# Will this change to a Trainium2 kernel pass its check?

The kernel runs 3 model parts in a row (falcon3, mt5d, qwen306) on the 8 cores of one Trainium2 chip. It is written with Tile and Bass and kept as a source tree under src/, which a build step joins into one file. The check builds it, runs it in the instruction-level simulator with the race detector on, and compares the outputs with a reference. The source before the change passes.

## The change

~~~diff
--- a/src/qwen306/cache.py
+++ b/src/qwen306/cache.py
@@ -21,9 +21,10 @@
     cos, sin = gains.of(env, "qwen306_cos"), gains.of(env, "qwen306_sin")
     nc.vector.tensor_scalar(sb["q_rot"][:], sb["q_rot"][:], sin, None, ALU.mult)
     nc.vector.scalar_tensor_tensor(sb["q_rope"][:], sb["ident32"][:], cos, sb["q_rot"][:], ALU.mult, ALU.add)
-def keys(env, bank):
+def keys(env, banks):
     nc, sb = env.nc, env.sb
     for b in range(c.B):
+        bank = banks[b % 2]
         yield f"loaded:q_kn{b // 4}"
         yield f"bank:{bank}"
         ps = env.ps.tile([128, c.ST, 128], BF16, bank, "kT")
@@ -36,6 +37,6 @@
         def empty():
             return copy(kT[:, b % 8, :], ps[:].rearrange("p s e -> p (s e)"))
         env.pipeline.run(engine, ps, [kn, sb["ident"]], [kT], fill, empty)
-        yield 4 * 0.07, 0.7
-    env.weaver.signal("keys")
+        yield 4 * 0.07, 0.7, "beside"
+    env.weaver.signal("keys", 0.7)
 
--- a/src/schedule.py
+++ b/src/schedule.py
@@ -33,7 +33,7 @@
     yield "sent:m0_s"
     yield "loaded:q_kn0"
     cache.rope_matrix(env)
-    yield from cache.keys(env, 2)
+    yield from cache.keys(env, (2, 5))
 def opens(env):
     yield "sent:m0_s"
     pairs = [("m0_w", "m_mixall0_w"), ("m1_s", "m_mixall1_s"), ("m1_w", "m_mixall1_w"), ("m2_s", "m_yall_s")]
@@ -76,10 +76,10 @@
         ("qwen306b", q_tasks.second_half(env, 6)),
         ("down_a1", ffn.down_part(env, a, 1, lambda env: env.weaver.signal("shares_a"))),
         ("down_b1", ffn.down_part(env, b, 1, lambda env: env.weaver.signal("shares_b"))),
+        ("keys", keys(env)),
         ("fold2", q_tasks.fold_gains(env, "sent:m0_w")),
         ("reduce_a", output.reduce(env, a)),
         ("memory", memory.task(env, 2, 5)),
-        ("keys", keys(env)),
         ("reduce_b", output.reduce(env, b)),
         ("store_a", output.store(env, a)),
         ("store_b", output.store(env, b)),
~~~

## Review

The diff moves the keys task earlier in the list of src/schedule.py, gives it banks 2 and 5 and tags its yields "beside". This read around both hunks asks which tasks stand before and after keys, and which of them name banks 2 or 5.

~~~text
$ cat -n src/schedule.py | sed -n '1,80p'
1	from src.common import consts, env as environment, exchange, gains
2	from src.falcon3 import config as f
3	from src.falcon3 import ffn, output
4	from src.falcon3 import plan as f_plan
5	from src.falcon3 import tasks as f_tasks
6	from src.mt5d import config as m
7	from src.mt5d import memory, prepare
8	from src.mt5d import plan as m_plan
9	from src.mt5d import tasks as m_tasks
10	from src.qwen306 import cache
11	from src.qwen306 import plan as q_plan
12	from src.qwen306 import tasks as q_tasks
13	URGENT = ("front", "project0", "hidden_a", "most", "rest", "short", "whole", "qwen306", "qwen306b")
14	DECLARED = ("f_mixall0", "f_mixall1", "f_xall0", "f_xall1")
15	def all_bufs():
16	    return consts.bufs() + gains.bufs() + f_plan.bufs() + m_plan.bufs() + q_plan.bufs()
17	def early(env):
18	    for b in m.BLOCKS.values():
19	        prepare.mask(env, b)
20	    cache.prepare(env)
21	def first_block(env):
22	    yield "hidden_a"
23	    parts = [((name, f"m_{name}all"), (f"got:{name}", f"m_{name}got")) for name, _ in m.PARTS]
24	    exchange.open(env, ("first", "m_firstall"), *parts[0], *parts[1], ("m0_s", "m_mixall0_s"))
25	    def send(env):
26	        m_tasks.send_first(env)
27	        m_tasks.send_part(env, 0)
28	    yield from ffn.down_part(env, f.BLOCKS[0], 0, send)
29	def second_block(env):
30	    yield from ffn.down_part(env, f.BLOCKS[1], 0, lambda env: m_tasks.send_part(env, 1))
31	    env.weaver.signal("sent:rest")
32	def keys(env):
33	    yield "sent:m0_s"
34	    yield "loaded:q_kn0"
35	    cache.rope_matrix(env)
36	    yield from cache.keys(env, 2)
37	def opens(env):
38	    yield "sent:m0_s"
39	    pairs = [("m0_w", "m_mixall0_w"), ("m1_s", "m_mixall1_s"), ("m1_w", "m_mixall1_w"), ("m2_s", "m_yall_s")]
40	    for b in f.BLOCKS:
41	        exchange.clear(env, f"f_y0all_{b.name}")
42	        pairs += [(f"y0s_{b.name}", f"f_yall_{b.name}"), (f"y0g_{b.name}", f"f_y0all_{b.name}")]
43	    exchange.open(env, *pairs)
44	    yield "sent:m1_s"
45	    exchange.open(env, ("q0", "q_recv0"), ("q1", "q_recv1"), ("m2_w", "m_yall_w"), ("m3_w", "m_y1all_w"))
46	def last_loads(env):
47	    for i, (event, arrived) in enumerate((("m2_s", "m_yall_s"), ("m1_w", "m_mixall1_w"))):
48	        yield event
49	        env.stream.wait_for(arrived)
50	        env.stream.open(f"burst{2 + i}")
51	def play(env):
52	    m_plan.window_loads(env)
53	    f_plan.loads(env)
54	    m_plan.loads(env)
55	    q_plan.loads(env)
56	    a, b = f.BLOCKS
57	    env.weaver.run([
58	        ("front", f_tasks.front(env, early)),
59	        ("opens", opens(env)),
60	        ("loads", last_loads(env)),
61	        ("spread", output.spread(env, (a, b), ("sent:m0_w", "sent:m1_s"))),
62	        ("fold", m_tasks.fold_gains(env, "sent:rest")),
63	        ("project0", f_tasks.project(env, 0)),
64	        ("hidden_a", ffn.hidden_part(env, a, 0)),
65	        ("project1", f_tasks.project(env, 1)),
66	        ("hidden_b", ffn.hidden_part(env, b, 0, grain=8)),
67	        ("hidden_a2", ffn.hidden_part(env, a, 1, grain=8)),
68	        ("hidden_b2", ffn.hidden_part(env, b, 1, grain=8)),
69	        ("down_a", first_block(env)),
70	        ("down_b", second_block(env)),
71	        ("most", m_tasks.add_part(env, 0, 5)),
72	        ("rest", m_tasks.add_part(env, 1, 5)),
73	        ("short", m_tasks.short(env, (6, 7, 6))),
74	        ("qwen306", q_tasks.chain(env, 6)),
75	        ("whole", m_tasks.block(env, m.BLOCKS["w"], (0, 3, 1))),
76	        ("qwen306b", q_tasks.second_half(env, 6)),
77	        ("down_a1", ffn.down_part(env, a, 1, lambda env: env.weaver.signal("shares_a"))),
78	        ("down_b1", ffn.down_part(env, b, 1, lambda env: env.weaver.signal("shares_b"))),
79	        ("fold2", q_tasks.fold_gains(env, "sent:m0_w")),
80	        ("reduce_a", output.reduce(env, a)),
~~~

The printed lines show keys now ahead of fold2, after down_b1, with memory taking banks 2 and 5 and whole taking (0, 3, 1). The diff of src/qwen306/cache.py touches the yields and the signal: what does keys write in the rest of that file, and under which events?

~~~text
$ cat -n src/qwen306/cache.py | sed -n '1,60p'
1	from concourse import mybir
2	from src.common import consts, gains
3	from src.common.arena import BF16
4	from src.common.pe import transpose
5	from src.qwen306 import config as c
6	ALU = mybir.AluOpType
7	def prepare(env):
8	    nc, sb = env.nc, env.sb
9	    rot = sb["q_rot"][:]
10	    consts.diagonal(nc, rot, 128, -1.0, ahead=-64)
11	    nc.gpsimd.affine_select(out=rot, in_=rot, pattern=[[-1, 128]], compare_op=ALU.not_equal, fill=1.0, base=64, channel_multiplier=1)
12	    nc.gpsimd.memset(sb["q_maskT"][:], 0.0)
13	    nc.gpsimd.affine_select(
14	        out=sb["q_maskT"][:], in_=sb["q_maskT"][:], pattern=[[-4, 4], [-1, 16], [0, 2]],
15	        compare_op=ALU.is_equal, fill=consts.OFF, base=0, channel_multiplier=1,
16	    )
17	    nc.gpsimd.memset(sb["q_qb"][:], 0.0)
18	    nc.gpsimd.memset(sb["q_qf"][:], 0.0)
19	def rope_matrix(env):
20	    nc, sb = env.nc, env.sb
21	    cos, sin = gains.of(env, "qwen306_cos"), gains.of(env, "qwen306_sin")
22	    nc.vector.tensor_scalar(sb["q_rot"][:], sb["q_rot"][:], sin, None, ALU.mult)
23	    nc.vector.scalar_tensor_tensor(sb["q_rope"][:], sb["ident32"][:], cos, sb["q_rot"][:], ALU.mult, ALU.add)
24	def keys(env, bank):
25	    nc, sb = env.nc, env.sb
26	    for b in range(c.B):
27	        yield f"loaded:q_kn{b // 4}"
28	        yield f"bank:{bank}"
29	        ps = env.ps.tile([128, c.ST, 128], BF16, bank, "kT")
30	        kn, kT = sb[f"q_kn{b // 4}"], sb[f"q_kT{b // 8}"]
31	        engine, copy = ((nc.vector, nc.vector.tensor_copy), (nc.scalar, nc.scalar.copy))[b % 2]
32	        def fill():
33	            for s in range(c.ST):
34	                last = transpose(env, ps[:, s, :], kn[:, b % 4, s, :])
35	            return last
36	        def empty():
37	            return copy(kT[:, b % 8, :], ps[:].rearrange("p s e -> p (s e)"))
38	        env.pipeline.run(engine, ps, [kn, sb["ident"]], [kT], fill, empty)
39	        yield 4 * 0.07, 0.7
40	    env.weaver.signal("keys")
~~~

The diff yields "bank:" events, a third element "beside" and a second argument to weaver.signal. This grep over src asks where the weaver is defined, who else uses "beside" and bank events, and who waits for "keys".

~~~text
$ grep -rnE 'beside|bank:|class .*Weaver|def signal|"keys"|q_kT|\bkT\b' src
src/schedule.py:82:        ("keys", keys(env)),
src/qwen306/plan.py:5:        Buf("q_kT0", [128, 8, c.PAST], BF16),
src/qwen306/plan.py:6:        Buf("q_kT1", [128, 8, c.PAST], BF16),
src/qwen306/attention.py:49:        nc.tensor.matmul(s[rows, 0 : c.PAST], lhsT=sb["q_qb"][:, b, :], rhs=sb[f"q_kT{b // 8}"][:, b % 8, :], start=b % 4 == 0, stop=b % 4 == 3)
src/qwen306/cache.py:28:        yield f"bank:{bank}"
src/qwen306/cache.py:29:        ps = env.ps.tile([128, c.ST, 128], BF16, bank, "kT")
src/qwen306/cache.py:30:        kn, kT = sb[f"q_kn{b // 4}"], sb[f"q_kT{b // 8}"]
src/qwen306/cache.py:37:            return copy(kT[:, b % 8, :], ps[:].rearrange("p s e -> p (s e)"))
src/qwen306/cache.py:38:        env.pipeline.run(engine, ps, [kn, sb["ident"]], [kT], fill, empty)
src/qwen306/cache.py:40:    env.weaver.signal("keys")
src/qwen306/tasks.py:28:    yield "keys"
src/common/weave.py:4:OPS = {"short": 0.22, "qwen306": 0.25, "qwen306b": 0.25, "whole": 0.45, "keys": 0.45, "reduce_a": 0.4, "reduce_b": 0.4}
src/common/weave.py:5:class Weaver:
src/common/weave.py:11:    def signal(self, name, delay=0.0):
src/common/weave.py:19:        if need is not None and need.startswith("bank:"):
src/common/weave.py:39:            if self.warm[0] <= self.now <= min(at - 0.5, self.warm[1]) and self.banks.get("bank:2", 0.0) <= self.now:
src/common/weave.py:81:            if held is not None and held.startswith("bank:"):
src/mt5d/memory.py:10:        yield f"bank:{bank}"
src/mt5d/memory.py:18:        yield 6 * 0.06, 0.9, "beside"
src/mt5d/memory.py:23:            yield f"bank:{bank}"
src/mt5d/memory.py:28:            yield cost(6, 320), 0.7, "beside"
src/mt5d/memory.py:32:        yield f"bank:{bank}"
src/mt5d/memory.py:37:        yield cost(6, c.HW), 0.5, "beside"
src/mt5d/attention.py:33:    yield cost(12, b.w) + cost(6, b.n), 0, "beside"
src/mt5d/attention.py:37:    yield cost(12, b.n), 0, "beside"
src/mt5d/attention.py:111:            yield cost(8, b.n), 0, "beside"
src/mt5d/ffn.py:47:    yield cost(2 * c.K, b.n), 0, "beside"
src/falcon3/output.py:18:        yield "bank:2"
src/falcon3/ffn.py:16:    yield "bank:2"
src/falcon3/tasks.py:46:    env.weaver.spawn(beside(env, acc))
src/falcon3/tasks.py:53:def beside(env, acc):
~~~

The grep gave the weaver in src/common/weave.py, with tests on banks at lines 19, 39 and 81, a reader of q_kT at src/qwen306/attention.py line 49 and a waiter on keys at src/qwen306/tasks.py line 28. This read asks whether the bank wait is a true lock and what the order of tasks and "beside" do.

~~~text
$ cat -n src/common/weave.py | sed -n '1,80p'
1	from src.common.pe import warm
2	PATIENCE = 1.3
3	OP = 0.3
4	OPS = {"short": 0.22, "qwen306": 0.25, "qwen306b": 0.25, "whole": 0.45, "keys": 0.45, "reduce_a": 0.4, "reduce_b": 0.4}
5	class Weaver:
6	    def __init__(self, env, order=None, known=None):
7	        self.known, self.met = known or {}, {}
8	        self.env, self.now, self.step, self.events, self.banks = env, 0.0, 0, {}, {}
9	        self.replay, self.order, self.log, self.born = order, [], [], 0
10	        self.free = {"vector": 0.0, "scalar": 0.0}
11	    def signal(self, name, delay=0.0):
12	        assert name not in self.events, name
13	        self.events[name] = None
14	        self._raised.append((name, delay))
15	    def spawn(self, generator):
16	        self._spawned.append(generator)
17	    def ready_at(self, task):
18	        at, need = task["at"], task["need"]
19	        if need is not None and need.startswith("bank:"):
20	            at = max(at, self.banks.get(need, 0.0))
21	        elif need is not None:
22	            when = self.events.get(need)
23	            at = float("inf") if when is None else max(at, when)
24	        return at
25	    def may_run(self, task, soon):
26	        pe = self.known.get((task["name"], task["steps"]), task["pe"])
27	        return task["name"] in self.urgent or self.now + pe <= soon + PATIENCE
28	    def new(self, name, generator):
29	        self.born += 1
30	        return dict(id=self.born, name=name, gen=generator, at=self.now, need=None, pe=0.0, steps=0)
31	    def choose(self, live):
32	        while True:
33	            soon = min((self.ready_at(t) for t in live if t["name"] in self.urgent), default=float("inf"))
34	            ready = [t for t in live if self.ready_at(t) <= self.now and self.may_run(t, soon)]
35	            if ready:
36	                return ready[0]
37	            at = min(self.ready_at(t) for t in live if self.ready_at(t) > self.now)
38	            assert at < float("inf"), f"tasks wait for ever: {[(t['name'], t['need']) for t in live]}"
39	            if self.warm[0] <= self.now <= min(at - 0.5, self.warm[1]) and self.banks.get("bank:2", 0.0) <= self.now:
40	                return None
41	            self.now = at
42	    def delay(self, task):
43	        if task["pe"] > 3.0:
44	            return 0.0
45	        late, op = 0.0, OPS.get(task["name"], OP)
46	        for engine, count in self.env.counts(self.step).items():
47	            start = max(self.now, self.free[engine])
48	            self.free[engine] = start + count * op
49	            late = max(late, start - self.now)
50	        return late
51	    def run(self, tasks, urgent, warm_times):
52	        self.urgent, self.warm = urgent, warm_times
53	        live = [self.new(name, gen) for name, gen in tasks]
54	        while live:
55	            if self.replay:
56	                task = next((t for t in live if t["id"] == self.replay[len(self.order)]), None)
57	            else:
58	                task = self.choose(live)
59	            self.order.append(task and task["id"])
60	            if task is None:
61	                warm(self.env, 1, 2)
62	                self.now += 0.45
63	                continue
64	            self.advance(live, task)
65	    def advance(self, live, task):
66	        held, task["need"], self._raised, self._spawned = task["need"], None, [], []
67	        self.step += 1
68	        self.env.begin(self.step)
69	        begun = self.now
70	        said = next(task["gen"], None)
71	        done = said is None
72	        said = said or (0.0, 0.0)
73	        if isinstance(said, str):
74	            task["need"] = said
75	        else:
76	            self.now += said[0]
77	            self.met[task["name"], task["steps"]] = task["pe"] = said[0]
78	            task["steps"] += 1
79	            through = self.now + said[1] + self.delay(task)
80	            task["at"] = self.now if len(said) > 2 else through
~~~

The lines of src/qwen306/cache.py call env.ps.tile with a bank, and env.pipeline.run with fill and empty. This grep asks where the pool ps and the pipeline are defined, and which lines take a tile from ps and with which bank.

~~~text
$ grep -rnE 'ps\.tile\(|class (Ps|Psum|Pipeline|Arena|Bank)|ps=|\.ps =|pipeline =|pool\.tile|psum' src
src/qwen306/attention.py:16:    ps = env.ps.tile([128, 512], F32, bank, "qkv")
src/qwen306/attention.py:27:    sums = env.ps.tile([128, 48], F32, bank + 1, "sums")
src/qwen306/attention.py:34:    turned = env.ps.tile([128, 48], F32, bank, "turned")
src/qwen306/attention.py:46:    s = env.ps.tile([128, 1024], F32, bank, "s")
src/qwen306/attention.py:60:    pt = env.ps.tile([128, 5, 128], BF16, bank, "pt")
src/qwen306/attention.py:68:    mix = env.ps.tile([128, 4, 16, 2], F32, bank + 1, "mix")
src/qwen306/cache.py:29:        ps = env.ps.tile([128, c.ST, 128], BF16, bank, "kT")
src/qwen306/blocks.py:15:    y = env.ps.tile([128, c.K, c.B], F32, bank, "y")
src/qwen306/blocks.py:34:    gu = env.ps.tile([128, 7, c.B], F32, bank, "gu")
src/qwen306/blocks.py:47:    y = env.ps.tile([128, c.K, c.B], F32, bank, "y")
src/qwen306/blocks.py:61:        rows = env.ps.tile([c.B, 4, 128], BF16, bank + 1 - i, "out")
src/common/arena.py:41:class Arena:
src/common/arena.py:47:            self.tiles[name] = self.pool.tile(b.shape, b.dtype, name=name, offset=b.offset)
src/common/arena.py:49:class Banks:
src/common/arena.py:54:        return self.pool.tile(list(shape), dtype, name=f"{name}_{self.count}", offset=bank * BANK)
src/common/gains.py:21:    ps = env.ps.tile([128, TOTAL], BF16, bank, "gains")
src/common/weave.py:30:        return dict(id=self.born, name=name, gen=generator, at=self.now, need=None, pe=0.0, steps=0)
src/common/env.py:13:        self.pipeline = Pipeline(self)
src/common/env.py:44:    with tc.tile_pool(name="arena", bufs=1) as sbuf, tc.psum_pool(name="banks", bufs=1) as psum:
src/common/env.py:46:        env = Env(tc, tc.nc, ins, outs, Arena(sbuf, plan), Banks(psum), sizes, order)
src/common/env.py:48:        with tc.collective(replica_groups=GROUPS, shared_outs=free, sems=sems) as cc:
src/common/exchange.py:62:    ps = env.ps.tile([rows, cols], F32, bank, name)
src/common/pe.py:14:    ps = env.ps.tile([128, 512], F32, bank, "warm")
src/common/pipeline.py:2:class Pipeline:
src/common/pipeline.py:7:    def run(self, engine, psum, reads, writes, fill, empty):
src/common/pipeline.py:11:        with self.env.tc.tile_critical(done={(full, 1): list(reads), (done, 1): [psum, *writes]}):
src/mt5d/memory.py:11:        ps = env.ps.tile([128, c.K, 128], BF16, bank, "memT")
src/mt5d/memory.py:24:            ps = env.ps.tile([128, 320], F32, bank, "kc")
src/mt5d/memory.py:33:        ps = env.ps.tile([128, c.HW], F32, bank, "vc")
src/mt5d/attention.py:14:    tile = env.ps.tile([128, 2 if b.sums else 3, n], F32, bank, name)
src/mt5d/attention.py:15:    sums = env.ps.tile([128, b.n], F32, b.sums, "norm")[:] if b.sums else tile[:, 2, :]
src/mt5d/attention.py:34:    k = env.ps.tile([128, 2, b.n], F32, banks[1], "k")
src/mt5d/attention.py:40:    pv = env.ps.tile([128, 2, c.HW], F32, banks[2], "v")
src/mt5d/attention.py:48:        tile = env.ps.tile([128, n], F32, banks[0], "s")
src/mt5d/attention.py:51:        views[0] = env.ps.tile([b.w, n], F32, banks[0], "s")
src/mt5d/attention.py:52:        views[1] = env.ps.tile([b.w, 2 * n], F32, banks[1], "s")
src/mt5d/attention.py:66:        pt = env.ps.tile([128, n, 128], BF16, banks[slot % 2], "pt")
src/mt5d/attention.py:76:    mix = env.ps.tile([128, 3, 128], F32, banks[2], "mix")
src/mt5d/attention.py:106:        y = env.ps.tile([128, hi - lo, b.n], F32, banks[j], "o")
src/mt5d/ffn.py:16:        part, sums = with_sums(env, b, banks[i], b.n, "gu") if i == 0 else (env.ps.tile([128, 2, b.n], F32, banks[i], "gu")[:], None)
(56 lines in all)
~~~

Line 80 of src/common/weave.py makes a "beside" task ready at once after its step; the shown lines end before bank holding. The grep placed PSUM tiles at bank offsets in src/common/arena.py. Given whole's banks (0, 3, 1), do the tiles of src/mt5d/attention.py stay inside one bank, and across which yields do they live?

~~~text
$ cat -n src/mt5d/attention.py | sed -n '8,87p'
8	from src.mt5d import config as c
9	ALU = mybir.AluOpType
10	ACT = mybir.ActivationFunctionType
11	def squares(env, b, x, tiles=slice(None)):
12	    env.nc.scalar.activation(env.sb[f"m_sq_{b.name}"][:, tiles, :], x, ACT.Square)
13	def with_sums(env, b, bank, n, name):
14	    tile = env.ps.tile([128, 2 if b.sums else 3, n], F32, bank, name)
15	    sums = env.ps.tile([128, b.n], F32, b.sums, "norm")[:] if b.sums else tile[:, 2, :]
16	    return tile[:, 0:2, :], sums
17	def inverse_rms(env, b, sums):
18	    inverse(env, env.sb[f"m_r_{b.name}"][:], sums, env.sb[f"m_sq_{b.name}"], c.K, c.D)
19	def query_groups(env, b, w, x, out):
20	    own = env.ds(env.half_pe * b.w, b.w) if b.split else slice(0, b.n)
21	    for m, at in enumerate(c.TILES):
22	        mm_group(env.nc, out[:, m, :], [(env.sb[w][:, k, at : at + 128], x[:, k, own]) for k in range(c.K)])
23	def take_queries(env, b, ps):
24	    own = env.ds(env.half_dve * b.w, b.w) if b.split else slice(0, b.n)
25	    row = env.sb[f"m_r_{b.name}"][:, own].unsqueeze(1).to_broadcast([128, 2, b.w])
26	    env.nc.vector.scalar_tensor_tensor(env.sb[f"m_q_{b.name}"][:, :, 0 : b.w], ps, c.SCALE, row, ALU.mult, ALU.mult)
27	def project_self(env, b, banks):
28	    nc, sb = env.nc, env.sb
29	    x, r = sb[b.x0], sb[f"m_r_{b.name}"]
30	    q, sums = with_sums(env, b, banks[0], b.w, "q")
31	    query_groups(env, b, "m_wq", x, q)
32	    inverse_rms(env, b, sums)
33	    yield cost(12, b.w) + cost(6, b.n), 0, "beside"
34	    k = env.ps.tile([128, 2, b.n], F32, banks[1], "k")
35	    for m, at in enumerate(c.TILES):
36	        mm_group(nc, k[:, m, :], [(sb["m_wk"][:, j, at : at + 128], x[:, j, :]) for j in range(c.K)])
37	    yield cost(12, b.n), 0, "beside"
38	    take_queries(env, b, q)
39	    nc.vector.tensor_tensor(sb[f"m_k_{b.name}"][:], k[:], r[:].unsqueeze(1).to_broadcast([128, 2, b.n]), ALU.mult)
40	    pv = env.ps.tile([128, 2, c.HW], F32, banks[2], "v")
41	    for i, (t, n) in enumerate(b.tiles):
42	        mm_group(nc, pv[0:n, i, :], [(x[:, j, t : t + n], sb["m_wv"][:, j, :]) for j in range(c.K)])
43	        nc.scalar.copy(sb[f"m_v_{b.name}"][0:n, i, :], pv[0:n, i, :])
44	    yield cost(6 * len(b.tiles), c.HW), 0.4
45	def scores(env, b, keys, n, banks):
46	    views = {}
47	    if b.slots == 1:
48	        tile = env.ps.tile([128, n], F32, banks[0], "s")
49	        views[0], starts, of = tile, (0, 0, 0), (0, 0, 0)
50	    else:
51	        views[0] = env.ps.tile([b.w, n], F32, banks[0], "s")
52	        views[1] = env.ps.tile([b.w, 2 * n], F32, banks[1], "s")
53	        starts, of = (0, 0, n), (0, 1, 1)
54	    for h, (tile, at) in enumerate(c.HEADS):
55	        _, row, rows = b.rows[h]
56	        q, lo, hi = env.sb[f"m_q_{b.name}"][at : at + 64, tile, 0:rows], starts[h], starts[h] + n
57	        cuts = [lo] + [x for x in (512, 1024) if lo < x < hi] + [hi]
58	        for x, y in zip(cuts, cuts[1:]):
59	            out = views[of[h]][row : row + rows, x:y]
60	            env.nc.tensor.matmul(out, lhsT=q, rhs=keys[at : at + 64, tile, x - lo : y - lo], start=True, stop=True)
61	    return [views[of[s]][:, starts[s] : starts[s] + n] for s in range(b.slots)]
62	def mixed(env, b, i, p, v, banks):
63	    nc, sb = env.nc, env.sb
64	    n, pts = len(v), [sb[f"m_pt_{b.name}{slot}"] for slot in range(b.slots)]
65	    for slot in range(b.slots):
66	        pt = env.ps.tile([128, n, 128], BF16, banks[slot % 2], "pt")
67	        engine, copy = ((nc.vector, nc.vector.tensor_copy), (nc.scalar, nc.scalar.copy))[slot % 2]
68	        def fill():
69	            for k in range(n):
70	                last = transpose(env, pt[:, k, 0 : b.width], p[slot][:, k * 128 : (k + 1) * 128], rows=b.width)
71	            return last
72	        def empty():
73	            return copy(pts[slot][:, 0:n, :], pt[:, :, 0 : b.width])
74	        env.pipeline.run(engine, pt, [p[slot], sb["ident"]], [pts[slot]], fill, empty)
75	    yield b.slots * (0.05 + 0.06 * n), 0.3 + 0.07 * n
76	    mix = env.ps.tile([128, 3, 128], F32, banks[2], "mix")
77	    for h, (tile, _) in enumerate(c.HEADS):
78	        if b.slots == 1 and h == 1:
79	            continue
80	        slot, row, rows = b.rows[h]
81	        cols = slice(0, 128) if b.slots == 1 and h == 0 else slice(row, row + rows)
82	        at = c.TILES[tile]
83	        pairs = [(v[k][:, at : at + 128], pts[slot][:, k, cols]) for k in range(n)]
84	        mm_group(nc, mix[:, h, 0 : cols.stop - cols.start], pairs)
85	    out = sb[f"m_mix{i}_{b.name}"]
86	    nc.vector.tensor_copy(out[0:64, 0, :], mix[0:64, 0, 0 : b.w])
87	    if b.slots == 1:
~~~

Lines 51-52 and 57 of src/mt5d/attention.py show score tiles of n and 2n columns cut at 512 and 1024, so tiles can leave one bank: a tile at whole's bank 3 likely reaches bank 5. The same file continues past line 87: does a yield stand between scores and the readers of the scores, and what n is passed?

~~~text
$ cat -n src/mt5d/attention.py | sed -n '87,150p'
87	    if b.slots == 1:
88	        nc.scalar.copy(out[64:128, 0, :], mix[64:128, 0, 64 : 64 + b.w])
89	        nc.vector.tensor_copy(out[64:128, 1, :], mix[64:128, 2, 0 : b.w])
90	    else:
91	        nc.vector.tensor_copy(out[64:128, :, :], mix[64:128, 1:3, 0 : b.w])
92	    exchange.gather(env, f"m{i}_{b.name}", out[:].rearrange("p m t -> p (m t)"))
93	    env.weaver.signal(f"m{i}_{b.name}", 5.0 if b.split else 4.0)
94	    env.weaver.signal(f"sent:m{i}_{b.name}")
95	    yield cost(3 * n, b.w), 0
96	def projected(env, b, i, w, x, out, gain, banks):
97	    nc, sb, row = env.nc, env.sb, gains.of(env, gain)
98	    yield f"m{i}_{b.name}"
99	    if i == 0:
100	        for arrived in (("m_mostgot", "m_restgot", "m_mixall0_s"), ("m_mixall1_s", "m_mixall0_w"))[b.split]:
101	            env.stream.wait_for(arrived)
102	        env.stream.open(f"burst{int(b.split)}")
103	    mix = sb[f"m_mixall{i}_{b.name}"][:].rearrange("p (g h) (m t) -> p g m h t", h=2, m=2)
104	    halves = 2 if b.split else 1
105	    for j, (lo, hi) in enumerate(b.groups):
106	        y = env.ps.tile([128, hi - lo, b.n], F32, banks[j], "o")
107	        for d in range(lo, hi):
108	            cols = slice(d * 128, (d + 1) * 128)
109	            target = y[:, d - lo, :].rearrange("p (h t) -> p h t", h=halves)
110	            mm_group(nc, target, [(sb[f"{w}{m}"][:, g, cols], mix[:, g, m, 0:halves]) for m in range(2) for g in range(c.G)])
111	            yield cost(8, b.n), 0, "beside"
112	        nc.vector.tensor_tensor(out[:, lo:hi, :], y[:], x[:, lo:hi, :], ALU.add)
113	        squares(env, b, out[:, lo:hi, :], tiles=slice(lo, hi))
114	        gained = row[:, lo:hi].unsqueeze(2).to_broadcast([128, hi - lo, b.n])
115	        nc.vector.tensor_tensor(sb[f"m_h_{b.name}"][:, lo:hi, :], out[:, lo:hi, :], gained, ALU.mult)
116	    yield 0, 0.5 + 0.003 * b.n
117	def self_attention(env, b, banks):
118	    sb, s_ = env.sb, b.name
119	    yield "folded:m_wv"
120	    yield from project_self(env, b, banks)
121	    parts = scores(env, b, sb[f"m_k_{s_}"], b.n, banks[:2])
122	    yield cost(3, b.n), 0.1
123	    neg, stat, mask = (sb[f"{name}_{s_}"] for name in ("m_neg", "m_stat", "m_mask"))
124	    p = [sb[f"m_ps_{s_}{i}"] for i in range(b.slots)]
125	    window = env.ds((1 - env.half_dve) * b.w, b.n) if b.split else slice(0, b.n)
126	    work = [(p[i][:, 0 : b.n], part, stat[:, i, :], neg[:, i, :]) for i, part in enumerate(parts)]
127	    yield from masked_softmax(env, work, mask[:, window], b.n, sb[f"m_r_{s_}"][0 : b.width, :])
128	    yield from mixed(env, b, 0, p, [sb[f"m_v_{s_}"][:, i, :] for i in range(len(b.tiles))], banks)
129	    yield "loaded:m_wo1"
130	    yield from projected(env, b, 0, "m_wo", sb[b.x0], sb[f"m_x1_{s_}"][:], "mt5d_g_c", banks)
131	def cross_attention(env, b, banks):
132	    sb, s_ = env.sb, b.name
133	    yield "loaded:m_wcq"
134	    q, sums = with_sums(env, b, banks[2], b.w, "q")
135	    query_groups(env, b, "m_wcq", sb[f"m_h_{s_}"], q)
136	    inverse_rms(env, b, sums)
137	    yield cost(12, b.w) + cost(6, b.n), 0.7
138	    take_queries(env, b, q)
139	    yield 0, 0.4
140	    yield "memory"
141	    parts = scores(env, b, sb["m_kc"], c.S, banks[:2])
142	    yield 1.0 + 0.2 * b.slots, 0.1
143	    stat, p = sb[f"m_stat_{s_}"], [sb[f"m_pc_{s_}{i}"] for i in range(b.slots)]
144	    yield from softmax(env, [(p[i][:], part, stat[:, 3 + i, :]) for i, part in enumerate(parts)], c.S)
145	    yield from mixed(env, b, 1, p, [sb["m_vc"][:, k, :] for k in range(c.SK)], banks)
146	    yield "loaded:m_wco1"
147	    yield from projected(env, b, 1, "m_wco", sb[f"m_x1_{s_}"], sb[f"m_x2_{s_}"][:], "mt5d_g_m", banks)
~~~

Lines 121-127 and 141-144 of src/mt5d/attention.py show yields between scores and softmax, and cross_attention waits for "memory" at line 140 before scores over c.S columns. The config named by its import line decides the span: what are c.S, n, w and slots in src/mt5d?

~~~text
$ grep -rnE 'BLOCKS|Block\(|slots|^ *S\b|SK\b|\bS, |\bB, |^B\b|^ST|PAST =|^PARTS|\bsums\b.*=|kn\{|q_kn|m_wck|loaded:m|memT|m_mem' src
src/schedule.py:18:    for b in m.BLOCKS.values():
src/schedule.py:28:    yield from ffn.down_part(env, f.BLOCKS[0], 0, send)
src/schedule.py:30:    yield from ffn.down_part(env, f.BLOCKS[1], 0, lambda env: m_tasks.send_part(env, 1))
src/schedule.py:34:    yield "loaded:q_kn0"
src/schedule.py:40:    for b in f.BLOCKS:
src/schedule.py:56:    a, b = f.BLOCKS
src/schedule.py:75:        ("whole", m_tasks.block(env, m.BLOCKS["w"], (0, 3, 1))),
src/qwen306/config.py:1:B, D, HEAD, FFN, PAST = 16, 1024, 128, 3072, 512
src/qwen306/config.py:6:ST = PAST // 128
src/qwen306/plan.py:13:        w += [Buf(f"q_kn{i}", [128, 4, c.ST, 128], BF16), Buf(f"q_v{i}", [128, 4, c.ST, 128], BF16)]
src/qwen306/plan.py:20:        Buf("q_maskT", [c.B, 128], BF16),
src/qwen306/plan.py:29:        Buf("q_vn", [c.B, 128], BF16),
src/qwen306/plan.py:31:        Buf("q_qb", [128, c.B, 32], BF16),
src/qwen306/plan.py:46:        Buf("q_out", [c.B, c.D], BF16),
src/qwen306/plan.py:52:        add(f"q_kn{i}", cache(ins["qwen306_k_past"])[:, i * 4 : i * 4 + 4], f"burst{i // 2}")
src/qwen306/attention.py:27:    sums = env.ps.tile([128, 48], F32, bank + 1, "sums")
src/qwen306/attention.py:28:    nc.tensor.matmul(sums[:], lhsT=sb["ones32"][:], rhs=sb["q_sq3"][:], start=True, stop=True)
src/qwen306/attention.py:54:    nc.tensor.matmul(new, lhsT=sb["q_maskT"][:], rhs=sb["ident"][0 : c.B, 0 : c.B], start=False, stop=True)
src/qwen306/attention.py:66:    nc.vector.tensor_copy(sb["q_pt"][0 : c.B, 4, :], pt[0 : c.B, 4, :])
src/qwen306/attention.py:69:    nc.tensor.matmul(mix[:].rearrange("p c b g -> p (c b g)"), lhsT=sb["q_vn"][:], rhs=sb["q_pt"][0 : c.B, 4, :], start=True, stop=False)
src/qwen306/cache.py:27:        yield f"loaded:q_kn{b // 4}"
src/qwen306/cache.py:30:        kn, kT = sb[f"q_kn{b // 4}"], sb[f"q_kT{b // 8}"]
src/qwen306/blocks.py:25:    total = sum8(env, sb["q_recv0"], 128, c.K * c.B, bank + 1, "qsum")
src/qwen306/blocks.py:58:    total = sum8(env, sb["q_recv1"], 128, c.K * c.B, bank, "qsum")
src/qwen306/blocks.py:61:        rows = env.ps.tile([c.B, 4, 128], BF16, bank + 1 - i, "out")
src/qwen306/tasks.py:27:    env.stream.note("q_wq", "q_wk", "q_wv", *(f"q_kn{i}" for i in range(4)))
src/mt5d/config.py:9:SK = S // 128
src/mt5d/config.py:14:        self.slots = 1 + rows[-1][0]
src/mt5d/config.py:15:        self.width = 128 if self.slots == 1 else w
src/mt5d/config.py:19:        self.sums = 4 if self.split else None
src/mt5d/config.py:21:PARTS = (("most", 128), ("rest", 64))
src/mt5d/config.py:22:BLOCKS = {
src/mt5d/config.py:23:    "s": Block("s", 16, 16, ((0, 0, 64), (0, 64, 32), (0, 96, 32)), "m_x0_s"),
src/mt5d/config.py:24:    "w": Block("w", 192, 96, ((0, 0, 96), (1, 0, 96), (2, 0, 96)), "m_x0_w"),
src/mt5d/plan.py:5:        Buf("m_mem0", [128, 3, c.D], BF16),
src/mt5d/plan.py:6:        Buf("m_mem1", [128, 2, c.D], BF16),
src/mt5d/plan.py:7:        Buf("m_memT", [128, c.K, c.S], BF16),
src/mt5d/plan.py:9:        Buf("m_vc", [128, c.SK, c.HW], BF16),
src/mt5d/plan.py:17:    out += [Buf(name, [128, c.K, c.HW], BF16) for name in ("m_wck", "m_wcv", "m_wq", "m_wk", "m_wv", "m_wcq")]
src/mt5d/plan.py:22:    for b in c.BLOCKS.values():
(85 lines in all)
~~~

src/mt5d/config.py line 24 gives block w n 192, w 96 and slots 0 to 2; c.S likely equals 640, the five tiles of m_mem0 and m_mem1. The diff's keys tile goes through Banks in src/common/arena.py line 49: what does it assign, how large is BANK, and does it refuse a tile whose bytes a live tile holds?

~~~text
$ cat -n src/common/arena.py | sed -n '1,54p'
1	from concourse import mybir
2	SBUF_BYTES = 207 * 1024
3	BANK = 2048
4	F32, BF16 = mybir.dt.float32, mybir.dt.bfloat16
5	WIDTH = {F32: 4, BF16: 2}
6	class Buf:
7	    def __init__(self, name, shape, dtype):
8	        self.name, self.shape, self.dtype = name, list(shape), dtype
9	        size = WIDTH[dtype]
10	        for n in shape[1:]:
11	            size *= n
12	        self.bytes = -(-size // 32) * 32
13	        self.offset = self.first = self.last = self.since = self.until = self.margin = None
14	def solve(bufs, slack=0.0):
15	    placed = []
16	    def apart(a, b):
17	        first, then = (a, b) if a.last < b.first else (b, a)
18	        margin = first.margin if first.margin > 5 else first.margin * slack
19	        return first.last < then.first and first.until + margin <= then.since
20	    for b in sorted(bufs, key=lambda b: (-b.bytes, b.first)):
21	        at = 0
22	        for o in sorted((o for o in placed if not apart(o, b)), key=lambda o: o.offset):
23	            if at + b.bytes <= o.offset:
24	                break
25	            at = max(at, o.offset + o.bytes)
26	        b.offset = at
27	        placed.append(b)
28	    return max(b.offset + b.bytes for b in placed)
29	def place(bufs, spans, clock, lent, loaded):
30	    used = [b for b in bufs if b.name in spans]
31	    for b in used:
32	        b.first, b.last = spans[b.name]
33	        b.since, b.until = clock[b.first], clock[b.last]
34	        b.margin = 12.0 if b.name in lent else 3.0
35	        if b.name in loaded:
36	            b.margin = 0.0
37	    for slack in (1.5, 1.0, 0.6, 0.3, 0.0):
38	        if solve(used, slack) <= SBUF_BYTES:
39	            return {b.name: b for b in used}
40	    raise AssertionError(f"SBUF plan needs {solve(used)} of {SBUF_BYTES} bytes")
41	class Arena:
42	    def __init__(self, pool, plan):
43	        self.pool, self.plan, self.tiles = pool, plan, {}
44	    def __getitem__(self, name):
45	        if name not in self.tiles:
46	            b = self.plan[name]
47	            self.tiles[name] = self.pool.tile(b.shape, b.dtype, name=name, offset=b.offset)
48	        return self.tiles[name]
49	class Banks:
50	    def __init__(self, pool):
51	        self.pool, self.count = pool, 0
52	    def tile(self, shape, dtype, bank, name="ps"):
53	        self.count += 1
54	        return self.pool.tile(list(shape), dtype, name=f"{name}_{self.count}", offset=bank * BANK)
~~~

Banks.tile gives offset bank times 2048 and checks no overlap, so block w's tile of 2n columns at bank 3 spans 5120 bytes when n is 640, likely reaching into bank 5. What does lib say that pool.tile with an offset does when an older overlapping tile is still read later?

~~~text
$ grep -rnE 'overlap.*(tile|releas|live|slot)|released.*(tile|access|use)|deadlock|use.?after.?(free|release)' lib/concourse
(library or docs, not printed)
~~~

The lib grep showed deadlock handling in tile_scheduler.py and bass_interp.py. The open hazard is the bank 5 kT tile of odd b meeting whole's score tile, which depends on when q_kn2 and q_kn3 load, since src/qwen306/plan.py line 52 puts them in burst1. Which loads share which bursts, and what opens and signals them?

~~~text
$ grep -rnE 'burst|loaded:|^S, |^D, |, S\b.*=|signal\("memory"|GBPS|RATE|BYTES_PER|rate|warm_times|def softmax|groups =' src
src/schedule.py:34:    yield "loaded:q_kn0"
src/schedule.py:47:    for i, (event, arrived) in enumerate((("m2_s", "m_yall_s"), ("m1_w", "m_mixall1_w"))):
src/schedule.py:50:        env.stream.open(f"burst{2 + i}")
src/qwen306/plan.py:52:        add(f"q_kn{i}", cache(ins["qwen306_k_past"])[:, i * 4 : i * 4 + 4], f"burst{i // 2}")
src/qwen306/plan.py:54:        add(buf, tiles(ins, name), "burst1")
src/qwen306/plan.py:56:        add(f"q_v{i}", cache(ins["qwen306_v_past"])[:, i * 4 : i * 4 + 4], f"burst{1 + i // 2}")
src/qwen306/plan.py:57:    add("q_wo", tiles(ins, "w_o"), "burst2")
src/qwen306/plan.py:59:        add(f"q_wg{i}", tiles(ins, "w_gate")[:, i * 4 : i * 4 + 4, :], "burst3")
src/qwen306/plan.py:60:        add(f"q_wu{i}", tiles(ins, "w_up")[:, i * 4 : i * 4 + 4, :], "burst3")
src/qwen306/plan.py:62:        add(f"q_wd{i}", tiles(ins, "w_down")[:, :, i * 512 : i * 512 + 512], "burst3")
src/qwen306/attention.py:17:    for i, (w, at) in enumerate((("q_wq", 0), ("q_wq", 128), ("q_wk", 0))):
src/qwen306/attention.py:59:    yield "loaded:q_v3"
src/qwen306/cache.py:27:        yield f"loaded:q_kn{b // 4}"
src/qwen306/blocks.py:14:    yield "loaded:q_wo"
src/qwen306/blocks.py:33:    yield "loaded:q_wu1"
src/qwen306/blocks.py:46:    yield "loaded:q_wd1"
src/qwen306/blocks.py:60:    for i, copy in enumerate((nc.vector.tensor_copy, nc.scalar.copy)):
src/qwen306/tasks.py:11:        yield f"loaded:{w}"
src/common/norm.py:18:    for i, part in enumerate(parts):
src/common/arena.py:35:        if b.name in loaded:
src/common/stream.py:2:RATE = 0.28e6
src/common/stream.py:44:        self.free_at = max(self.free_at, env.weaver.now) + env.sizes[name] * 128 / RATE + pause
src/common/stream.py:45:        env.weaver.events[f"loaded:{name}"] = self.free_at + LATENCY
src/common/weave.py:51:    def run(self, tasks, urgent, warm_times):
src/common/weave.py:52:        self.urgent, self.warm = urgent, warm_times
src/common/pe.py:4:    for i, (lhsT, rhs) in enumerate(pairs):
src/common/softmax.py:6:def softmax(env, parts, n):
src/mt5d/config.py:1:D, HEAD, FFN, S = 768, 64, 2048, 640
src/mt5d/config.py:20:        self.groups = ((0, 2), (2, 4), (4, 6)) if self.split else ((0, 6),)
src/mt5d/plan.py:58:        for i, at in enumerate(c.TILES):
src/mt5d/plan.py:64:    rows("m_wco", "w_co", "burst0")
src/mt5d/plan.py:66:        add(buf, tiles(name), "burst0")
src/mt5d/memory.py:8:        yield f"loaded:m_mem{s // 3}"
src/mt5d/memory.py:19:    yield "loaded:m_wck"
src/mt5d/memory.py:20:    for m, at in enumerate(c.TILES):
src/mt5d/memory.py:29:    yield "loaded:m_wcv"
src/mt5d/memory.py:38:    env.weaver.signal("memory", 0.5)
src/mt5d/attention.py:21:    for m, at in enumerate(c.TILES):
src/mt5d/attention.py:35:    for m, at in enumerate(c.TILES):
src/mt5d/attention.py:41:    for i, (t, n) in enumerate(b.tiles):
(61 lines in all)
~~~

src/mt5d/config.py line 1 sets S to 640, so 2n floats are 5120 bytes from bank 3: banks 3 and 4 and 1024 bytes of bank 5. The grep shows q_kn2 and q_kn3 in burst1 but no load time. Since Banks.tile passes offset, what do the docs say of a tile placed over one that later code still reads?

~~~text
$ grep -rnE '(overlap|same (bytes|memory|slot|offset)|offset=).*|waits? for .*releas|(old|earlier|previous) tile|still (live|read|used)|after (it|its|the) .*releas' docs
(library or docs, not printed)
~~~

docs/trainium-docs/programming-models/02-tile.md lines 48 and 62 say that overlapping offset tiles are allowed, that Tile holds back a new tile's first write until the tiles written before it on its bytes have been used for the last time, and that a single instruction whose input tile and output tile share bytes makes the compile fail with a deadlock. Does the check on the changed kernel stop with a deadlock?

## Verdict

1. The change puts the kT tile of odd b (src/qwen306/cache.py) in bank 5, makes the steps "beside" and lists keys before fold2 and memory.
2. Bank 5 against memory: both yield "bank:5" (src/mt5d/memory.py lines 10, 23, 32); src/common/weave.py line 20 delays the step. The code that sets the hold, past line 80, was not read.
3. Bank 5 against whole: its banks are (0, 3, 1) (src/schedule.py line 75). src/mt5d/attention.py line 52 places 2n floats at bank 3. In cross_attention n is S = 640: 2 * 640 * 4 = 5120 bytes from 3 * 2048 = 6144 to 11264. Bank 5 begins at 10240, so kT shares 1024 bytes.
4. Before, memory ended ahead of those scores through line 140, and keys held bank 2. Now nothing read orders keys with these scores; whole yields no bank event in attention.py lines 121-147, and lines 142-144 yield before the softmax reads the scores.
5. q_kn2 and q_kn3 wait for burst1, opened at line 102 once m0_w arrives, so the later keys likely run inside whole's gaps. The exact times were not read: this stays open.
6. If they meet, kT's first write waits for the softmax, while kT's copy for odd b stands ahead on the scalar engine, where the softmax likely also has work: a cycle.
7. The signal now carries a delay of 0.7; src/qwen306/tasks.py line 28 waits for it. The overlap weighs most: deadlock.

Forecast: deadlock.

## The check

~~~text
tile_stack_falcon3_mt5d_qwen306.py: 38 modules, 1858 lines
E   concourse.bass_interp.DeadlockException: Deadlock detected!
E   Tile kT_111_2854 (needed by I-4545, InstRemoteWaitInc from src/common/pipeline.py:11) is waiting for a slot of tag 'offset=10240 bytes=2048 bufs=1 align_bytes=32' of pool 'banks' (bufs=1); live tiles on the bytes of that tag's free slots: s_109_2830.
E   If tiles on the same bytes must be live at the same time, give one of them other bytes, for example with offset= or a larger ring window.
Core 0 deadlocked waiting for tile slot kT_111_2854 (space=PSUM, bytes=262144, tag=Some("offset=10240 bytes=2048 bufs=1 align_bytes=32_banks_100")) in I-4545
(cores stuck: [0]; every core's waits and its program are in check.log)
1 failed
~~~

## Finding the cause

The output shows that tile kT_111_2854 at offset 10240 finds s_109_2830 live on its bytes at the build. src/common/weave.py was read only to line 80. How do the lines after it hold a bank, and what happens when a task resumed from a bank event yields another event?

~~~text
$ cat -n src/common/weave.py | sed -n '65,100p'
65	    def advance(self, live, task):
66	        held, task["need"], self._raised, self._spawned = task["need"], None, [], []
67	        self.step += 1
68	        self.env.begin(self.step)
69	        begun = self.now
70	        said = next(task["gen"], None)
71	        done = said is None
72	        said = said or (0.0, 0.0)
73	        if isinstance(said, str):
74	            task["need"] = said
75	        else:
76	            self.now += said[0]
77	            self.met[task["name"], task["steps"]] = task["pe"] = said[0]
78	            task["steps"] += 1
79	            through = self.now + said[1] + self.delay(task)
80	            task["at"] = self.now if len(said) > 2 else through
81	            if held is not None and held.startswith("bank:"):
82	                self.banks[held] = through
83	        place = live.index(task)
84	        live[place:place] = [self.new(task["name"] + "+", generator) for generator in self._spawned]
85	        for name, delay in self._raised:
86	            self.events[name] = self.now + delay
87	        if done:
88	            live.remove(task)
89	        self.log.append((round(begun, 2), task["name"], said))
~~~

Lines 81-82 hold a bank only as a time, and a task may yield a second event after a bank event. The grep showed memory.py signalling "memory" at line 38, which cross_attention awaits at its line 140. Does every tile that memory takes finish inside its step, and is the signal after its last bank use?

~~~text
$ cat -n src/mt5d/memory.py | sed -n '1,40p'
1	from src.common.arena import BF16, F32
2	from src.common.pe import cost, mm_group, transpose
3	from src.mt5d import config as c
4	def task(env, bank, second):
5	    sb = env.sb
6	    yield "attended"
7	    for s in range(c.SK):
8	        yield f"loaded:m_mem{s // 3}"
9	        bank, second = second, bank
10	        yield f"bank:{bank}"
11	        ps = env.ps.tile([128, c.K, 128], BF16, bank, "memT")
12	        mem, memT = sb[f"m_mem{s // 3}"], sb["m_memT"]
13	        def fill():
14	            for k in range(c.K):
15	                last = transpose(env, ps[:, k, :], mem[:, s % 3, k * 128 : (k + 1) * 128])
16	            return last
17	        out(env, s % 2, ps, [mem, sb["ident"]], memT, memT[:, :, s * 128 : (s + 1) * 128], ps[:], fill)
18	        yield 6 * 0.06, 0.9, "beside"
19	    yield "loaded:m_wck"
20	    for m, at in enumerate(c.TILES):
21	        for lo, hi in ((0, 320), (320, 640)):
22	            bank, second = second, bank
23	            yield f"bank:{bank}"
24	            ps = env.ps.tile([128, 320], F32, bank, "kc")
25	            w, memT, kc = sb["m_wck"], sb["m_memT"], sb["m_kc"]
26	            pairs = [(w[:, k, at : at + 128], memT[:, k, lo:hi]) for k in range(c.K)]
27	            out(env, m, ps, [w, memT], kc, kc[:, m, lo:hi], ps[:], lambda: mm_group(env.nc, ps[:], pairs))
28	            yield cost(6, 320), 0.7, "beside"
29	    yield "loaded:m_wcv"
30	    for s in range(c.SK):
31	        bank, second = second, bank
32	        yield f"bank:{bank}"
33	        ps = env.ps.tile([128, c.HW], F32, bank, "vc")
34	        w, memT, vc = sb["m_wcv"], sb["m_memT"], sb["m_vc"]
35	        pairs = [(memT[:, k, s * 128 : (s + 1) * 128], w[:, k, :]) for k in range(c.K)]
36	        out(env, 1 - s % 2, ps, [w, memT], vc, vc[:, s, :], ps[:], lambda: mm_group(env.nc, ps[:], pairs))
37	        yield cost(6, c.HW), 0.5, "beside"
38	    env.weaver.signal("memory", 0.5)
39	def out(env, which, ps, reads, target, to, source, fill):
40	    nc = env.nc
~~~

Banks are also passed by number through src/schedule.py and by functions outside the printed part of the tile grep. Which other PSUM tiles does falcon3 place, and which of them name bank 5?

~~~text
$ grep -rnE 'ps\.tile\(|sum8\(|, bank=|bank = |banks\)|banks\[|BANKS|, 5\)|\(5,' src/falcon3
src/falcon3/config.py:11:    def __init__(self, name, half, banks):
src/falcon3/output.py:19:        ps = env.ps.tile([b.n, 128], F32, 2, "y0")
src/falcon3/attention.py:8:    s = env.ps.tile([128, keys], F32, 4 + h, "s")
src/falcon3/attention.py:14:    pt = env.ps.tile([128, h + 1, 128], BF16, 6, "pt")
src/falcon3/attention.py:20:    mix = env.ps.tile([128, 2, 128], F32, 7, "mix")
src/falcon3/ffn.py:17:    ps = env.ps.tile([128, c.H], F32, 2, "r")
src/falcon3/ffn.py:26:    ps = env.ps.tile([128, 4, b.n], F32, b.banks[i % 2], "gu")
src/falcon3/ffn.py:45:    ps = env.ps.tile([128, n, b.n], F32, bank, "down")
src/falcon3/ffn.py:67:            warm(env, 3, 5)
src/falcon3/ffn.py:82:        yield from down(env, b, 8 * part + 4 * i, 4, b.banks[i])
src/falcon3/qkv.py:7:    lo, hi = (env.ps.tile([128, 2, c.T], F32, b, "qk") for b in range(2))
src/falcon3/qkv.py:8:    return lo, hi, [env.ps.tile([128, c.T], F32, 2 + h, "v") for h in range(2)]
src/falcon3/prep.py:20:    cs = env.ps.tile([128, 2, c.T], BF16, 4, "cs")
src/falcon3/prep.py:27:    rb = env.ps.tile([128, c.T], F32, 5, "rb")
src/falcon3/prep.py:36:    ps = env.ps.tile([128, 4, 2, 2, 64], BF16, 6 + g % 2, "xt")
src/falcon3/prep.py:51:    ps = env.ps.tile([128, 2, c.T], BF16, 6, "xown")
src/falcon3/oproj.py:10:    y = [env.ps.tile([128, c.H + m], F32, 2 * m + h, "o") for m in range(2)]
src/falcon3/tasks.py:13:    warm(env, 9, 5)
~~~

The failed build printed the live tile s_109_2830 against kT_111_2854. check.log holds the whole output: does it name other live tiles, or instructions that stand in the same cycle?

~~~text
$ grep -rnE 'kT_|\bs_1[0-9]+|live tiles|stuck|waiting for' check.log
2:Core 0, ins I-4546, InstRemoteWaitInc from src/common/pipeline.py:11 deadlocked waiting for instruction I-4545, InstRemoteWaitInc from src/common/pipeline.py:11 to start in instruction I-4546
3:Core 0, ins I-4547, InstNoOp from src/common/pipeline.py:11 deadlocked waiting for instruction I-4546, InstRemoteWaitInc from src/common/pipeline.py:11 to start in instruction I-4547
4:Core 0, ins I-4547, InstNoOp from src/common/pipeline.py:11 deadlocked waiting for instruction I-4545, InstRemoteWaitInc from src/common/pipeline.py:11 to start in instruction I-4547
5:Core 0, ins I-2856, BassTileCriticalSection from src/common/pipeline.py:11 deadlocked waiting for instruction I-4546, InstRemoteWaitInc from src/common/pipeline.py:11 to start in instruction I-2856
6:Core 0, ins I-2856, BassTileCriticalSection from src/common/pipeline.py:11 deadlocked waiting for instruction I-4545, InstRemoteWaitInc from src/common/pipeline.py:11 to start in instruction I-2856
7:Core 0, ins I-2856, BassTileCriticalSection from src/common/pipeline.py:11 deadlocked waiting for instruction I-4547, InstNoOp from src/common/pipeline.py:11 to start in instruction I-2856
8:Core 0, ins I-2863, InstRemoteWaitInc from src/common/pipeline.py:11 deadlocked waiting for instruction I-2856, BassTileCriticalSection from src/common/pipeline.py:11 to start in instruction I-2863
9:Core 0, ins I-2864, InstRemoteWaitInc from src/common/pipeline.py:11 deadlocked waiting for instruction I-4546, InstRemoteWaitInc from src/common/pipeline.py:11 to complete in instruction I-2864
10:Core 0, ins I-2864, InstRemoteWaitInc from src/common/pipeline.py:11 deadlocked waiting for instruction I-4545, InstRemoteWaitInc from src/common/pipeline.py:11 to complete in instruction I-2864
11:Core 0, ins I-2864, InstRemoteWaitInc from src/common/pipeline.py:11 deadlocked waiting for instruction I-2856, BassTileCriticalSection from src/common/pipeline.py:11 to start in instruction I-2864
12:Core 0, ins I-2864, InstRemoteWaitInc from src/common/pipeline.py:11 deadlocked waiting for instruction I-2863, InstRemoteWaitInc from src/common/pipeline.py:11 to start in instruction I-2864
13:Core 0, ins I-4548, InstNoOp from src/common/pipeline.py:11 deadlocked waiting for instruction I-2856, BassTileCriticalSection from src/common/pipeline.py:11 to start in instruction I-4548
14:Core 0, ins I-4548, InstNoOp from src/common/pipeline.py:11 deadlocked waiting for instruction I-2864, InstRemoteWaitInc from src/common/pipeline.py:11 to start in instruction I-4548
15:Core 0, ins I-4549, InstNoOp from src/common/pipeline.py:11 deadlocked waiting for instruction I-2856, BassTileCriticalSection from src/common/pipeline.py:11 to start in instruction I-4549
16:Core 0, ins I-4550, InstRemoteWaitInc from src/common/pipeline.py:11 deadlocked waiting for instruction I-2864, InstRemoteWaitInc from src/common/pipeline.py:11 to complete in instruction I-4550
[cut]
~~~

memory.py takes and empties each tile inside one step, after an event "attended", and signals after its last bank use. src/falcon3/ffn.py lines 26, 45 and 82 place tiles on b.banks; the log lines shown name no other live tile. Which bank numbers are b.banks, who signals "attended", and where does add_part use bank 5?

~~~text
$ grep -rnE 'Block\(\"|banks = |attended|def add_part|, bank\)|bank, |banks, |banks\[|cross_attention|self_attention' src
src/qwen306/attention.py:13:def project(env, bank):
src/qwen306/attention.py:16:    ps = env.ps.tile([128, 512], F32, bank, "qkv")
src/qwen306/attention.py:34:    turned = env.ps.tile([128, 48], F32, bank, "turned")
src/qwen306/attention.py:44:def attend(env, bank):
src/qwen306/attention.py:46:    s = env.ps.tile([128, 1024], F32, bank, "s")
src/qwen306/attention.py:60:    pt = env.ps.tile([128, 5, 128], BF16, bank, "pt")
src/qwen306/cache.py:27:        bank = banks[b % 2]
src/qwen306/cache.py:30:        ps = env.ps.tile([128, c.ST, 128], BF16, bank, "kT")
src/qwen306/blocks.py:12:def out_projection(env, bank):
src/qwen306/blocks.py:15:    y = env.ps.tile([128, c.K, c.B], F32, bank, "y")
src/qwen306/blocks.py:22:def first_sum(env, bank):
src/qwen306/blocks.py:31:def ffn(env, bank):
src/qwen306/blocks.py:34:    gu = env.ps.tile([128, 7, c.B], F32, bank, "gu")
src/qwen306/blocks.py:44:def down(env, bank):
src/qwen306/blocks.py:47:    y = env.ps.tile([128, c.K, c.B], F32, bank, "y")
src/qwen306/blocks.py:55:def output(env, bank):
src/qwen306/blocks.py:58:    total = sum8(env, sb["q_recv1"], 128, c.K * c.B, bank, "qsum")
src/qwen306/tasks.py:15:def take(env, bank):
src/qwen306/tasks.py:17:    total = sum8(env, sb["m_yall_s"], 128, 96, bank, "y1")[:].rearrange("p (k t) -> p k t", k=6)
src/qwen306/tasks.py:23:def chain(env, bank):
src/qwen306/tasks.py:25:    yield from take(env, bank)
src/qwen306/tasks.py:26:    yield from attention.project(env, bank)
src/qwen306/tasks.py:29:    yield from attention.attend(env, bank)
src/qwen306/tasks.py:30:    yield from blocks.out_projection(env, bank)
src/qwen306/tasks.py:31:def second_half(env, bank):
src/qwen306/tasks.py:32:    yield from blocks.first_sum(env, bank)
src/qwen306/tasks.py:33:    yield from blocks.ffn(env, bank)
src/qwen306/tasks.py:34:    yield from blocks.down(env, bank)
src/qwen306/tasks.py:35:    yield from blocks.output(env, bank)
src/common/arena.py:52:    def tile(self, shape, dtype, bank, name="ps"):
src/common/gains.py:20:def build(env, bank):
src/common/gains.py:21:    ps = env.ps.tile([128, TOTAL], BF16, bank, "gains")
src/common/weave.py:8:        self.env, self.now, self.step, self.events, self.banks = env, 0.0, 0, {}, {}
src/common/weave.py:82:                self.banks[held] = through
src/common/exchange.py:61:def sum8(env, recv, rows, cols, bank, name="sum"):
src/common/exchange.py:62:    ps = env.ps.tile([rows, cols], F32, bank, name)
src/common/pe.py:13:def warm(env, n, bank):
src/common/pe.py:14:    ps = env.ps.tile([128, 512], F32, bank, "warm")
src/mt5d/config.py:23:    "s": Block("s", 16, 16, ((0, 0, 64), (0, 64, 32), (0, 96, 32)), "m_x0_s"),
src/mt5d/config.py:24:    "w": Block("w", 192, 96, ((0, 0, 96), (1, 0, 96), (2, 0, 96)), "m_x0_w"),
(83 lines in all)
~~~

This read follows from ffn.py line 82 of the falcon3 grep, where down takes b.banks[i]. Do the tiles of hidden_part and down live across yields, so that an odd kT tile could meet one of them as well?

~~~text
$ cat -n src/falcon3/ffn.py | sed -n '12,90p'
12	    nc.vector.tensor_reduce(ss[:, 0:1], sb[f"f_xall{h}"][:, :, 2 * c.H : c.SEND], AX.XY, ALU.add)
13	    inv_rms(env, ss[:, 1:2], ss[:, 0:1], c.D)
14	    nc.vector.tensor_scalar(diag[:], sb["ident32"][:], ss[:, 1:2], None, ALU.mult)
15	    yield 0, 1.4
16	    yield "bank:2"
17	    ps = env.ps.tile([128, c.H], F32, 2, "r")
18	    nc.tensor.matmul(ps[:], lhsT=sb["ones32"][:], rhs=diag[:], start=True, stop=True)
19	    nc.vector.tensor_copy(sb[f"f_r{h}"][:], ps[:])
20	    own_residual(env, h)
21	    yield 0.4, 0.4
22	    env.weaver.signal(f"r{h}")
23	def hidden(env, b, i, grain):
24	    nc, sb = env.nc, env.sb
25	    x = [sb[f"f_xall{b.half}"][:, k // 2, k % 2 * c.H : (k % 2 + 1) * c.H] for k in range(c.KT)]
26	    ps = env.ps.tile([128, 4, b.n], F32, b.banks[i % 2], "gu")
27	    for j in range(4):
28	        w, m = ("f_wg", "f_wu")[j // 2], (2 * i + j % 2) % 4
29	        cols = slice(m * 128, (m + 1) * 128)
30	        for k in range(c.KT):
31	            nc.tensor.matmul(ps[:, j, :], lhsT=gate_up(env, w, i // 2, k)[:, cols], rhs=x[k], start=k == 0, stop=k == c.KT - 1)
32	            if (k + 1) % grain == 0:
33	                yield cost(grain, b.n), 0
34	    env.weaver.spawn(gate(env, b, i, ps))
35	def gate(env, b, i, ps):
36	    sb, t, gu = env.sb, env.sb[f"f_t_{b.name}"][:, i % 2], env.sb[f"f_gu_{b.name}"][:, i % 2]
37	    yield f"r{b.half}"
38	    env.nc.vector.tensor_tensor(gu, ps[:], sb[f"f_r{b.half}"][:].unsqueeze(1).to_broadcast([128, 4, b.n]), ALU.mult)
39	    yield from silu_gate(env, sb[f"f_hid_{b.name}"][:, 2 * i : 2 * i + 2, :], gu[:, 0:2, :], gu[:, 2:4, :], t, 2 * b.n)
40	    env.weaver.signal(f"hid_{b.name}{i}")
41	def down(env, b, lo, n, bank):
42	    nc, sb = env.nc, env.sb
43	    hid, share, wd = sb[f"f_hid_{b.name}"], sb[f"f_y_{b.name}"], [sb[f"f_wd{k}{lo // 8}"] for k in range(4)]
44	    y = share[:].rearrange("p r (m t) -> p (r m) t", m=2)[:, lo : lo + n, :]
45	    ps = env.ps.tile([128, n, b.n], F32, bank, "down")
46	    engine, copy = ((nc.scalar, nc.scalar.copy), (nc.vector, nc.vector.tensor_copy))[lo // n % 2]
47	    for j in range(n):
48	        at = (lo + j) % 8 * 128
49	        pairs = [(wd[k // 2][:, k % 2, at : at + 128], hid[:, k, :]) for k in range(c.HT)]
50	        if j < n - 1:
51	            mm_group(nc, ps[:, j, :], pairs)
52	        else:
53	            env.pipeline.run(engine, ps, [hid, *wd], [share], lambda: mm_group(nc, ps[:, j, :], pairs), lambda: copy(y, ps[:]))
54	        yield cost(c.HT, b.n), 0
55	def own_residual(env, h):
56	    for part in range(2):
57	        low = env.sb["f_low"][:, env.ds(env.pid_dve + 8 * part, 1)]
58	        mine, res = env.sb[f"f_mine{h}{part}"], env.sb[f"f_res{h}"]
59	        env.nc.vector.tensor_scalar(mine[:], res[:].rearrange("p m t -> p (m t)"), low, None, ALU.mult)
60	def add_residual(env, b, part):
61	    own = env.sb[f"f_y_{b.name}"][:, env.ds(env.pid_dve % 4 + 4 * part, 1), :]
62	    env.nc.vector.tensor_tensor(own, own, env.sb[f"f_mine{b.half}{part}"][:].unsqueeze(1), ALU.add)
63	def hidden_part(env, b, part, grain=16):
64	    if part == 0:
65	        yield f"x1{b.half}"
66	        if b.half == 0:
67	            warm(env, 3, 5)
68	        env.weaver.spawn(inverse(env, b.half))
69	    else:
70	        yield f"hid_{b.name}0"
71	    yield f"loaded:f_wu{part}1"
72	    for i in (2 * part, 2 * part + 1):
73	        if i == 3:
74	            yield f"hid_{b.name}1"
75	        yield from hidden(env, b, i, grain)
76	    if part == 1:
77	        env.weaver.signal(f"hidden_{b.name}")
78	def down_part(env, b, part, after):
79	    yield f"hid_{b.name}{c.HT // 2 - 1}"
80	    yield f"loaded:f_wd3{part}"
81	    for i in range(2):
82	        yield from down(env, b, 8 * part + 4 * i, 4, b.banks[i])
83	    add_residual(env, b, part)
84	    yield 0, 0.7
85	    after(env)
~~~

Lines 45 and 54 of src/falcon3/ffn.py keep a down tile live across yields on b.banks, so those numbers matter; the capped list did not reach falcon3 config or "attended". What banks do a and b get there?

~~~text
$ grep -rnE 'banks|BLOCKS|Block\(|attended' src/falcon3
src/falcon3/config.py:11:    def __init__(self, name, half, banks):
src/falcon3/config.py:12:        self.name, self.half, self.banks, self.t0, self.n = name, half, banks, half * H, H
src/falcon3/config.py:13:BLOCKS = (Block("a", 0, (3, 4)), Block("b", 1, (0, 1)))
src/falcon3/plan.py:48:    for b in c.BLOCKS:
src/falcon3/ffn.py:26:    ps = env.ps.tile([128, 4, b.n], F32, b.banks[i % 2], "gu")
src/falcon3/ffn.py:82:        yield from down(env, b, 8 * part + 4 * i, 4, b.banks[i])
src/falcon3/tasks.py:52:    env.weaver.signal("attended")
src/falcon3/tasks.py:63:        yield "attended"
~~~

On the mt5d side, how does add_part at bank 5 use its tile, and how does block pass its banks (0, 3, 1) to attention and the feed-forward part?

~~~text
$ grep -rnE 'attended|def |banks|bank|yield' src/mt5d/tasks.py
8:def send_first(env):
14:def send_part(env, i):
22:def add_part(env, i, bank):
25:    yield name
26:    total = sum8(env, sb[f"m_{name}all"], 128, c.K * own, bank, "x0")
31:    yield 0.5, 0.3
32:def fold_gains(env, event):
33:    yield event
35:        yield f"loaded:{w}"
37:        yield 0, 1.5
39:def block(env, b, banks):
40:    yield "hidden_a"
44:        yield f"got:{name}"
49:        yield 0, 0.9
50:    yield from attention.self_attention(env, b, banks)
51:    yield from attention.cross_attention(env, b, banks)
52:    yield from ffn.shares(env, b, banks)
53:    yield from ffn.output(env, b, banks)
54:def short(env, banks):
56:    yield "hidden_a"
58:    yield "first"
60:    total = sum8(env, sb["m_firstall"], 128, 96, banks[0], "x0")
63:    yield 0.4, 0.3
64:    yield from attention.self_attention(env, b, banks)
65:    yield from attention.cross_attention(env, b, banks)
66:    yield from ffn.shares(env, b, banks)
~~~

src/falcon3/config.py line 13 gives blocks a and b banks (3, 4) and (0, 1), so their down tiles stay off bank 5; src/falcon3/tasks.py line 52 signals "attended". The lines of mt5d/tasks.py show sum8 in add_part, line 26, before its yield. Does using bank 5 for keys just until memory has signalled free the build of the cycle?

The build names kT_111_2854 at offset 10240 (bank 5) and the live tile s_109_2830. scores in src/mt5d/attention.py line 52 places 2 * 640 floats, 5120 bytes, at bank 3 (offset 6144), which end at 11264, inside bank 5. cross_attention yields at line 142 before the softmax at line 144 reads the tile, and keys likely took bank 5 while that tile was still to be read. The kT tile then waits for a reader that comes later in the program, likely behind its own instructions. Memory was safe in bank 5 because line 140 waits for its signal; keys has no such order. The diff's (2, 5) in src/schedule.py set it off. The patch keeps keys in bank 2 once "memory" is signalled; an earlier kT tile is filled and emptied within its step.

~~~diff
--- a/src/qwen306/cache.py
+++ b/src/qwen306/cache.py
@@ -27,6 +27,9 @@
         bank = banks[b % 2]
         yield f"loaded:q_kn{b // 4}"
         yield f"bank:{bank}"
+        if bank != banks[0] and "memory" in env.weaver.events:
+            bank = banks[0]
+            yield f"bank:{bank}"
         ps = env.ps.tile([128, c.ST, 128], BF16, bank, "kT")
         kn, kT = sb[f"q_kn{b // 4}"], sb[f"q_kT{b // 8}"]
         engine, copy = ((nc.vector, nc.vector.tensor_copy), (nc.scalar, nc.scalar.copy))[b % 2]
~~~

The build likely finishes without the slot wait, because bank 5 is left to the scores once memory has signalled, and the check likely passes. The remaining risk is a shifted order of the tasks that brings another pair of tiles together.

~~~text
tile_stack_falcon3_mt5d_qwen306.py: 38 modules, 1861 lines
Relative error of output 0 in the simulator: 4.513e-03
Relative error of output 1 in the simulator: 7.266e-03
Relative error of output 2 in the simulator: 7.130e-03
1 passed
~~~

## Why

In `src/mt5d/attention.py`, line 52 places block w's second score tile at bank 3. In `cross_attention` it ends at byte 11264, past bank 5's start at 10240. Line 142 yields before line 144 hands the scores to the softmax, so the changed `keys` could take bank 5 there. By `02-tile.md`, line 48, an offset tile's first write waits for the last use of tiles written earlier on its bytes. The build stopped with `kT_111_2854` waiting while `s_109_2830` was live; the printed lines show neither which call made the latter nor which instruction closes the cycle. The patch kept the new place and "beside", turned odd tiles to bank 2 once "memory" was signalled, and passed.

In these runs, `keys` taking bank 5 without regard to "memory" failed, while `keys` kept to bank 2 after that signal held.

Read before the verdict: src/schedule.py:1-80, src/qwen306/cache.py:1-60, src/common/weave.py:1-80, src/mt5d/attention.py:8-87, src/mt5d/attention.py:87-150, src/common/arena.py:1-54.
